# Will this change to a Trainium2 kernel pass its check?

The kernel runs 3 model parts in a row (wan, longf, mobilellm) on the 8 cores of one Trainium2 chip. It is written with Tile and Bass and kept as a source tree under src/, which a build step joins into one file. The check builds it, runs it in the instruction-level simulator with the race detector on, and compares the outputs with a reference. The source before the change passes.

## The change

~~~diff
--- a/src/common/consts.py
+++ b/src/common/consts.py
@@ -5,7 +5,7 @@
 def bufs(stages):
     last = stages[-1]
     return [
-        Buf("tables", (128, 2, 128), F32, stages[0], stages[1]),
+        Buf("tables", (128, 2, 128), F32, stages[0], "w_att"),
         Buf("ident", (128, 128), BF16, stages[0], last),
         Buf("turn", (128, 128), BF16, stages[0], last),
         Buf("half", (128, 128), BF16, stages[0], last),
--- a/src/longf/layer.py
+++ b/src/longf/layer.py
@@ -13,7 +13,8 @@
     x = a["l_x"]
     half = lambda v, t: v[:, :, TILE * t:TILE * t + TILE]
     z = [sublayer.start_sum(ctx, half(x, t), "b_o") for t in range(2)]
-    play((qkv.project(ctx), None), (beside, None))
+    project = qkv.project(ctx)
+    play((project, 1), (beside, 1), (project, 1), (beside, 1), (project, None), (beside, None))
     net.land(ctx.halo_k, nc.tensor)
     mix, x1, hid = ([a.next(n) for _ in range(2)] for n in ("l_mix", "l_x1", "l_hid"))
     look = attention.attend(ctx, mix)
--- a/src/mobilellm/sublayer.py
+++ b/src/mobilellm/sublayer.py
@@ -82,5 +82,5 @@
         cols = slice(WIDTH * c, WIDTH * c + WIDTH)
         nc.vector.tensor_add(y[:, cols], x1[:, cols], got[:, 0, :])
         done(c)
-    yield from share_and_add(ctx, "m_down", "m_part", "m_in_d", 3, product, finish, add)
+    yield from share_and_add(ctx, "m_down", "m_part", "m_in_d", 3, product, finish, add, lag=1)
 
--- a/src/schedule.py
+++ b/src/schedule.py
@@ -26,14 +26,14 @@
     arena = Arena(sbuf, [*ring_bufs(stages, "w_cross"), *consts.bufs(stages), *wan_plan.bufs(), *longf_plan.bufs(stages[0]), *mobilellm_plan.bufs(stages[0])], stages)
     ctx = Ctx(nc, tc, ins, outs, arena, Banks(psum))
     ctx.net, ctx.rank, ctx.tables = Net(tc), nc.partition_id(), Tables(nc)
-    ctx.stream = Stream(tc, arena, wan_plan.loads(ins) + longf_plan.loads(ins) + mobilellm_plan.loads(ins), "w_up.4")
+    ctx.stream = Stream(tc, arena, wan_plan.loads(ins, ctx.rank) + longf_plan.loads(ins) + mobilellm_plan.loads(ins), "w_up.4")
     holds = [nc.dram_tensor(f"y{i}_hold", shape, BF16) for i, shape in enumerate(([1024, 1536], [640, 768]))]
     with tc.manual_schedule():
         ctx.consts = consts.Consts(ctx)
         handed = []
-        wan.run(ctx, lambda c: (longf_qkv.halo_buffers(c), mobilellm.clear_first(c)), lambda: (longf_start.fetches(ctx), mobilellm_start.fetches(ctx)),
+        rest = wan.run(ctx, lambda c: (longf_qkv.halo_buffers(c), mobilellm.clear_first(c)), lambda: (longf_start.fetches(ctx), mobilellm_start.fetches(ctx)),
                 chain(longf.prepare(ctx), mobilellm.prepare(ctx)), lambda: handed.append(longf_handover.send(ctx)))
-        longf.run(ctx, handed[0], wan_output.rows(ctx), lambda: handed.append(mobilellm_handover.send_columns(ctx)))
+        longf.run(ctx, handed[0], chain(rest, wan_output.rows(ctx)), lambda: handed.append(mobilellm_handover.send_columns(ctx)))
         longf_output.rows(ctx)
         rows = mobilellm_handover.send_rows(ctx)
         h = mobilellm_handover.columns(ctx, handed[1])
--- a/src/wan/layer.py
+++ b/src/wan/layer.py
@@ -7,33 +7,34 @@
     clear_first(ctx)
     start.inputs(ctx)
     ctx.stream.ahead(3)
-    start.source_vectors(ctx)
     start.vectors(ctx)
     ctx.stream.ahead(4)
     start.memory_rows(ctx)
-    ctx.stream.ahead(3)
+    start.source_vectors(ctx)
+    ctx.stream.ahead(1)
     start.more_vectors(ctx)
     fetch_more()
     ctx.consts.cast()
     mod.activate(ctx)
+    mod.condition(ctx)
+    part, res = mod.own_part(ctx, ["w_mod_a"]), [a.next("x0h") for _ in range(2)]
     for t in range(2):
         ln1.stats(ctx, t)
-    mod.condition(ctx)
-    part = mod.own_part(ctx)
-    for t in range(2):
-        ln1.normalize(ctx, t)
-        next(part)
-    res = [a.next("x0h") for _ in range(2)]
-    ln1.residual(ctx, 0, res[0])
+    ln1.normalize(ctx, 0)
     drain(part)
-    sent = mod.post(ctx)
+    ln1.normalize(ctx, 1)
     start.products(ctx)
-    start.source_products(ctx)
-    start.rotary(ctx)
-    ln1.residual(ctx, 1, res[1])
-    mod.land(ctx, sent)
+    drain(mod.land(ctx, 0, ctx.nc.tensor))
     ln1.modulate(ctx)
     return res
+def after_keys(ctx, res):
+    start.rotary(ctx)
+    yield
+    for t in range(2):
+        ln1.residual(ctx, t, res[t])
+        yield
+    start.source_products(ctx)
+    yield
 def keys(ctx):
     a, nc, vec = ctx.arena, ctx.nc, ctx.vecs["early"]
     sq, sums = a.next("sq"), []
@@ -72,17 +73,20 @@
     yield from source.project(ctx)
     ctx.source_sent = source.send(ctx)
 def before_out(ctx):
-    mod.biases(ctx)
-    yield
+    yield from mod.own_part(ctx, ["w_mod_b.0", "w_mod_b.1"])
     yield from source.finish(ctx, ctx.source_sent)
     ctx.net.retire("source", ctx.nc.vector)
+    yield from mod.land(ctx, 24, ctx.nc.tensor)
+    mod.biases(ctx)
     yield
 def run(ctx, clear_first, fetch_more, prepare, half_done):
     a, net, nc = ctx.arena, ctx.net, ctx.nc
     ctx.k_in, ctx.v_in, ctx.sums = [a.next("k_in") for _ in range(3)], [a.next("v_in") for _ in range(3)], {}
     res = begin(ctx, clear_first, fetch_more)
-    k, v = keys(ctx), values(ctx)
-    play((k, HEADS + 2), (v, 2), (k, None), (v, None), (queries(ctx), None), (source_positions(ctx), None))
+    k, v, small = keys(ctx), values(ctx), after_keys(ctx, res)
+    play((k, 1), (small, 1), (k, HEADS + 1), (small, 1), (v, 2), (k, None), (v, None), (small, 1), (queries(ctx), None), (small, None))
+    ctx.stream.hold(net, ctx.arrivals[-1])
+    drain(source_positions(ctx))
     ctx.vecs["wan"].turn(TURN)
     proj.query_scale(ctx, "q", ctx.q_sums, a["qstat"], a["qstat_in"], a["rq"])
     pieces = before_out(ctx)
@@ -97,15 +101,16 @@
     play((look, 3))
     for t in ctx.arrivals[3:]:
         net.land(t, nc.tensor)
-    play((look, 4), (pieces, 1), (look, 3), (out[0], 1), (look, 1), (out[0], 1), (look, 1), (out[0], 1), (look, 1), (out[0], 1), (look, 1),
-         (out[0], 1), (look, 1), (out[0], 1), (pieces, 1), (look, None), (out[0], 1), (pieces, 1), (query[0], 1))
+    play((look, 2), (pieces, 1), (look, 1), (pieces, 2), (look, 1), (pieces, 1), (look, 1), (pieces, 1), (look, 1), (pieces, 2), (look, 1), (pieces, 2),
+         (look, 1), (pieces, None), (out[0], 1), (look, 1), (out[0], 1), (look, 1), (out[0], 1), (look, 1), (out[0], 1), (look, 1),
+         (out[0], 1), (look, 1), (out[0], 1), (look, None), (out[0], 1), (query[0], 1))
     for name in ("k_near", "k_far", "k_hop", "v_near", "v_far", "v_hop"):
         net.retire(name, nc.tensor)
     mix2, xb2 = [a.next("mixT") for _ in range(2)], [a.next("x2") for _ in range(2)]
     seek = [cross.attend(ctx, t, cq[t], stat[t], stat_in[t], rc[t], mix2[t]) for t in range(2)]
     out2 = [reduce.attention_out(ctx, t, "w_co", mix2[t], xb2[t], "in_co", res=xb[t], bias_row=2) for t in range(2)]
     norm = [ffn.norm(ctx, t, xb2[t]) for t in range(2)]
-    play((query[0], 1), (pieces, None), (out[1], 1), (query[0], 2), (out[1], 1), (query[0], 1), (out[1], 1), (seek[0], 1), (out[1], 1), (seek[0], 3),
+    play((query[0], 1), (out[1], 1), (query[0], 2), (out[1], 1), (query[0], 1), (out[1], 1), (seek[0], 1), (out[1], 1), (seek[0], 3),
          (out[1], 1), (seek[0], 1), (out[1], 1), (seek[0], 1), (out[1], 1), (query[1], 1), (seek[0], 1), (query[1], 2), (seek[0], None),
          (out2[0], 1), (query[1], 1), (out2[0], 1), (query[1], 1), (out2[0], 1), (seek[1], 1), (out2[0], 1),
          (seek[1], 3), (out2[0], 1), (seek[1], 1), (out2[0], 1), (seek[1], 1), (out2[0], 1), (norm[0], 1), (seek[1], 1), (norm[0], 1),
@@ -115,5 +120,7 @@
     play((up[0], 3), (out2[1], 1), (up[0], 1), (out2[1], 1), (up[0], 1), (out2[1], 1), (norm[1], 1), (up[0], 1), (norm[1], 1),
          (ffn.halve(ctx, 0, xb2[0]), None), (up[0], 1), (norm[1], 1), (up[0], 1), (norm[1], None), (up[0], None), (ffn.halve(ctx, 1, xb2[1]), None), (prepare, 1),
          (up[1], 3), (prepare, 1), (up[1], 3), (prepare, None), (up[1], None))
-    drain(ffn.down(ctx, half_done))
+    down = ffn.down(ctx, half_done)
+    play((down, 6))
+    return down
 
--- a/src/wan/mod.py
+++ b/src/wan/mod.py
@@ -14,37 +14,40 @@
     rows = ctx.arena["cond_rows"]
     ctx.tables.use(SILU)
     ctx.nc.scalar.activation(rows[:], rows[:], ACT.Silu)
-def own_part(ctx):
-    nc, a = ctx.nc, ctx.arena
-    cond, ps = a["condT"], ctx.banks.take((0,), (128, 9), F32)
-    for c in range(3):
-        w = ctx.stream.get(f"w_mod.{c}", shape=(12, 384))
+def own_part(ctx, slots):
+    nc, a, n = ctx.nc, ctx.arena, 3 * len(slots)
+    cond, ps, own, rows = a["condT"], ctx.banks.take((0,), (128, n), F32), a.next("mod_own"), a.next("mod_rows")
+    for c, slot in enumerate(slots):
+        w = ctx.stream.get(slot, shape=(12, 384))
         for j in range(3):
             accumulate(nc, ps[:, 3 * c + j:3 * c + j + 1],
                        [(w[:, k, 128 * j:128 * j + 128], cond[:, k:k + 1]) for k in range(KT)])
-        yield
-    nc.vector.tensor_add(a["mod_own"][:], ps[:], ctx.vecs["b_mod"].col("b_mod", 0, 9))
-    ps = ctx.banks.take((1,), (9, 128), F32)
-    nc.tensor.transpose(ps[:], a["mod_own"][:], ctx.consts.exact[:])
-    nc.vector.tensor_copy(a["mod_rows"][:], ps[:])
     yield
-def post(ctx):
-    dst, src = ctx.arena["mods_rows"], ctx.arena["mod_rows"]
-    return ctx.net.post("mod", lambda r: [Send(q, dst[9 * r:9 * r + 9, :], src[:], 8) for q in range(RANKS)], [dst], [src])
-def land(ctx, t):
-    nc, a = ctx.nc, ctx.arena
-    ctx.net.land(t, nc.tensor)
-    ps = ctx.banks.take((1,), (128, 72), F32)
-    nc.tensor.transpose(ps[:], a["mods_rows"][:], ctx.consts.exact[:72, :72])
-    nc.vector.tensor_copy(a["mods"][:], ps[:])
-    for i in range(2):
-        nc.vector.tensor_scalar(a["mod_plus"][:, i, :], mod(ctx, 3 * i + 1, 0, KT), 1.0, None, op0=ALU.add)
+    nc.vector.tensor_copy(own[:, 0:n], ps[:])
+    yield
+    ps = ctx.banks.take((0,), (n, 128), F32)
+    nc.tensor.transpose(ps[:], own[:, 0:n], ctx.consts.exact[:])
+    yield
+    nc.vector.tensor_copy(rows[0:n], ps[:])
+    dst = a.next("mods_rows")
+    ctx.mod_sent = n, dst, ctx.net.post(f"mod{n}", lambda r: [Send(q, dst[n * r:n * r + n, :], rows[0:n], 8) for q in range(RANKS)], [dst], [rows])
+    yield
+def land(ctx, at, engine):
+    nc, a, (n, rows, t) = ctx.nc, ctx.arena, ctx.mod_sent
+    ctx.net.land(t, engine)
+    ps = ctx.banks.take((0,), (128, RANKS * n), F32)
+    nc.tensor.transpose(ps[:], rows[0:RANKS * n], ctx.consts.exact[:RANKS * n, :RANKS * n])
+    yield
+    nc.vector.tensor_add(a["mods"][:, at:at + RANKS * n], ps[:], ctx.vecs["b_mod"].col("b_mod", at, RANKS * n))
+    i = 0 if at == 0 else 1
+    nc.vector.tensor_scalar(a["mod_plus"][:, i, :], mod(ctx, 3 * i + 1, 0, KT), 1.0, None, op0=ALU.add)
+    ctx.net.retire(f"mod{n}", nc.vector)
+    yield
 def biases(ctx):
     nc, a, vec = ctx.nc, ctx.arena, ctx.vecs["wan"]
     for i, (k, b) in enumerate(((2, "b_o"), (5, "b_down"))):
         nc.vector.scalar_tensor_tensor(a["mod_bias"][:, i, :], mod(ctx, k, 0, KT), 0.5, vec.col(b, 0, KT), op0=ALU.mult, op1=ALU.mult)
     nc.vector.tensor_scalar(a["mod_bias"][:, 2, :], vec.col("b_co", 0, KT), 0.5, None, op0=ALU.mult)
-    ctx.net.retire("mod", nc.vector)
 def mod(ctx, i, k=0, n=1):
     a = 12 * i + k
     return ctx.arena["mods"][:, a:a + n]
--- a/src/wan/plan.py
+++ b/src/wan/plan.py
@@ -1,3 +1,4 @@
+from concourse import bass
 from src.common.arena import Buf
 from src.common.stream import Load, tall
 from src.common.types import BF16, F32
@@ -6,16 +7,16 @@
 def bufs():
     s = "w_start"
     return [
-        Buf("cond_rows", (12, 128), BF16, s, s), Buf("condT", (128, 12), BF16, s, s),
-        Buf("b_vrows", (16, 128), BF16, s, s), Buf("b_vcols", (128, 16), F32, s, s),
+        Buf("cond_rows", (12, 128), BF16, s, s), Buf("condT", (128, 12), BF16, s, "w_att"),
+        Buf("b_vrows", (72, 128), BF16, s, s), Buf("b_vcols", (128, 72), F32, s, "w_att"),
         Buf("e_vrows", (24, 128), BF16, s, "w_mod"), Buf("e_vcols", (128, 24), F32, s, "w_q"),
         Buf("w_vrows", (96, 128), BF16, s, "w_mem"), Buf("w_vcols", (128, 96), F32, s, "w_down"),
         Buf("s_vrows", (8, 128), BF16, s, "w_mod"), Buf("s_vcols", (128, 8), F32, s, "w_mem"),
         Buf("bg", (128, 12), F32, s, "w_q"), Buf("gg", (128, 2), F32, s, "w_mem"), Buf("bg_source", (128, 2), F32, s, "w_mem"),
-        Buf("mod_own", (128, 9), F32, s, "w_mod"), Buf("mod_rows", (9, 128), F32, s, "w_att"),
-        Buf("mods_rows", (72, 128), F32, s, "w_mod"), Buf("mods", (128, 72), F32, s, "w_down"),
+        Buf("mod_own", (128, 6), F32, s, "w_att", copies=2), Buf("mod_rows", (6, 128), F32, s, "w_att", copies=2),
+        Buf("mods_rows", (48, 128), F32, s, "w_att", copies=2), Buf("mods", (128, 72), F32, s, "w_down"),
         Buf("mod_plus", (128, 2, KT), F32, s, "w_up"), Buf("mod_bias", (128, 3, KT), F32, s, "w_down"),
-        Buf("x_rows", (128, 2, 1536), BF16, s, "w_mod"), Buf("n_rows", (128, 2, 1536), BF16, s, "w_mod"),
+        Buf("x_rows", (128, 2, 1536), BF16, s, "w_q"), Buf("n_rows", (128, 2, 1536), BF16, s, "w_mod"),
         Buf("bn", (128, 2, 3, 6), F32, s, s), Buf("mv", (128, 2, 2), F32, s, s),
         Buf("nT", (128, 2, KT, 128), BF16, s, "w_mod"),
         Buf("mem_rows", (128, 2, 1536), BF16, s, "w_mem"), Buf("memT", (128, KT, MEM), BF16, "w_q", "w_mem"),
@@ -23,7 +24,7 @@
         Buf("ck_sq", (128, 2, MEM), BF16, "w_mem", "w_mem"), Buf("ck_sum", (1, MEM), F32, "w_mem", "w_att"), Buf("ck_sums", (8, MEM), F32, s, "w_att"),
         Buf("x0h", (128, KT, 128), BF16, s, "w_cross", copies=2), Buf("x2h", (128, 2, KT, 128), BF16, "w_up", "w_down"),
         Buf("hT", (128, 2, KT, 128), BF16, "w_mod", "w_q"),
-        Buf("cs_rows", (128, 2, 2, 64), BF16, s, "w_mod"), Buf("cs_twice", (128, 2, 2, 128), BF16, s, "w_mod"),
+        Buf("cs_rows", (128, 2, 2, 64), BF16, s, "w_kv"), Buf("cs_twice", (128, 2, 2, 128), BF16, s, "w_kv"),
         Buf("cosT", (128, T), F32, s, "w_q"), Buf("sinT", (128, T), F32, s, "w_q"),
         Buf("xg", (128, 2, T), BF16, "w_kv", "w_q", copies=3), Buf("sq", (128, 6, T), BF16, "w_kv", "w_q"),
         Buf("t1", (128, 2, T), F32, "w_kv", "w_q", copies=2), Buf("t3", (128, 2, T), F32, "w_kv", "w_kv", copies=3),
@@ -53,17 +54,18 @@
         Buf("x3T", (128, KT, T), BF16, "w_down", "l_qkv"), Buf("x3b", (128, 8, 6, 32), BF16, "w_down", "l_att"),
         Buf("y_rows", (128, 2, 1536), BF16, "w_out", "m_out"),
     ]
-def loads(ins):
-    out = []
+def loads(ins, rank):
+    out = [Load("w_mod_a", ((0, 128, (12, 384)), None, tall(ins["wan_w_mod"], bass.ds(rank * 384, 384))))]
     def tall12(w, c, n=384):
         out.append(Load(f"{w}.{c}", ((0, 128, (12, n)), None, tall(ins["wan_" + w], slice(384 * c, 384 * c + n)))))
-    for c in range(3):
-        tall12("w_mod", c)
     for w in ("w_k", "w_v", "w_q"):
         for c in range(2):
             tall12(w, c)
     out.append(Load("w_ckv", ((0, 128, (12, 192)), None, tall(ins["wan_w_ck"], slice(0, 192))),
                     ((12 * 192, 128, (12, 192)), None, tall(ins["wan_w_cv"], slice(0, 192)))))
+    for c in range(2):
+        at = bass.ds(rank * 768 + 3072 + 384 * c, 384)
+        out.append(Load(f"w_mod_b.{c}", ((0, 128, (12, 384)), None, tall(ins["wan_w_mod"], at))))
     for w in ("w_o", "w_cq", "w_co"):
         for c in range(2):
             if w == "w_cq":
--- a/src/wan/specs.py
+++ b/src/wan/specs.py
@@ -1,7 +1,6 @@
 SIDE, GROUP, ALL = "hbm", ("core_a", "core_b"), ("core_a", "core_b", "hbm")
 def specs():
-    out = {"wan_x": (GROUP, None), "wan_cos": (GROUP, None), "wan_sin": (GROUP, None),
-           "wan_w_mod": (None, ALL), "wan_b_mod": (ALL,)}
+    out = {"wan_x": (GROUP, None), "wan_cos": (GROUP, None), "wan_sin": (GROUP, None)}
     for n in ("q", "k", "v", "cq"):
         out[f"wan_w_{n}"], out[f"wan_b_{n}"] = (None, SIDE), (SIDE,)
     out["wan_w_ck"] = out["wan_w_cv"] = (None, ALL)
~~~

## Review

The change moves loads, stages, waits and engine order in src/wan, src/longf, src/mobilellm, src/common/consts.py and src/schedule.py. The hazards of memory start in src/common/arena.py. How does Arena place a Buf, and how long does it live?

~~~text
$ cat -n src/common/arena.py | sed -n '1,69p'
1	from dataclasses import dataclass
2	from concourse import bass, mybir
3	BANK = 2048
4	LIMIT = 212_800
5	@dataclass(frozen=True)
6	class Buf:
7	    name: str
8	    shape: tuple
9	    dtype: object
10	    first: str
11	    last: str
12	    copies: int = 1
13	    @property
14	    def slot_bytes(self):
15	        n = 1
16	        for d in self.shape[1:]:
17	            n *= d
18	        return -(-n * mybir.dt.size(self.dtype) // 32) * 32
19	    @property
20	    def bytes(self):
21	        return self.slot_bytes * self.copies
22	def place(bufs, stages):
23	    at = {s: i for i, s in enumerate(stages)}
24	    span = {b.name: (at[b.first], at[b.last]) for b in bufs}
25	    long = lambda b: 1 + span[b.name][1] - span[b.name][0]
26	    for key in (lambda b: -b.bytes * long(b), lambda b: -b.bytes * long(b) ** 2, lambda b: -b.bytes * long(b) ** 0.5,
27	                lambda b: (-long(b), -b.bytes), lambda b: -b.bytes, lambda b: (span[b.name][0], -b.bytes)):
28	        placed, lost = _lowest(sorted(bufs, key=key), span)
29	        if not lost:
30	            return placed
31	    raise AssertionError(f"SBUF plan: no room for {lost}")
32	def _lowest(bufs, span):
33	    placed = {}
34	    for b in bufs:
35	        lo, hi = span[b.name]
36	        assert lo <= hi, b.name
37	        taken = sorted((placed[o.name], placed[o.name] + o.bytes) for o in bufs
38	                       if o.name in placed and span[o.name][0] <= hi and lo <= span[o.name][1])
39	        off = 0
40	        for a, z in taken:
41	            if off + b.bytes <= a:
42	                break
43	            off = max(off, z)
44	        if off + b.bytes > LIMIT:
45	            return placed, b.name
46	        placed[b.name] = off
47	    return placed, None
48	class Arena:
49	    def __init__(self, pool, bufs, stages):
50	        self.pool, self.bufs = pool, {b.name: b for b in bufs}
51	        assert len(self.bufs) == len(bufs), "two buffers of one name"
52	        self.offsets, self.made, self.turn = place(bufs, stages), {}, {}
53	    def __getitem__(self, name):
54	        if name not in self.made:
55	            self.made[name] = self.next(name)
56	        return self.made[name]
57	    def next(self, name):
58	        b = self.bufs[name]
59	        turn = self.turn[name] = self.turn.get(name, -1) + 1
60	        off = self.offsets[name] + b.slot_bytes * (turn % b.copies)
61	        return self.pool.tile(list(b.shape), b.dtype, name=f"{name}_{turn}", offset=off)
62	class Banks:
63	    def __init__(self, pool):
64	        self.pool, self.turn, self.count = pool, {}, 0
65	    def take(self, ring, shape, dtype):
66	        turn = self.turn[ring] = self.turn.get(ring, -1) + 1
67	        self.count += 1
68	        bank = ring[turn % len(ring)]
69	        return self.pool.tile(list(shape), dtype, name=f"ps{self.count}", offset=bank * BANK)
~~~

src/wan/plan.py also imports from src/common/stream.py. How does Stream place loads in ring slots, and what do ahead and get do?

~~~text
$ cat -n src/common/stream.py | sed -n '1,51p'
1	from src.common.arena import Buf
2	from src.common.types import BF16
3	SLOT = 4608
4	SLOTS, MORE = 10, 3
5	def ring_bufs(stages, more_from):
6	    return [Buf("ring", (128, SLOT), BF16, stages[0], stages[-1], copies=SLOTS), Buf("ring_more", (128, SLOT), BF16, more_from, stages[-1], copies=MORE)]
7	class Load:
8	    def __init__(self, name, *parts):
9	        self.name, self.parts = name, parts
10	    def issue(self, tc, slot, sem):
11	        with tc.tile_critical(done={(sem, 16 * len(self.parts)): [slot]}):
12	            for where, cols, src in self.parts:
13	                dst = view(slot, *where)
14	                tc.nc.sync.dma_start(out=dst if cols is None else dst[:, :, cols], in_=src).then_inc(sem, 16)
15	class Stream:
16	    def __init__(self, tc, arena, loads, grow_at):
17	        self.tc, self.arena, self.loads = tc, arena, list(loads)
18	        self.issued, self.slots = 0, {}
19	        self.sems = [tc.alloc_semaphore(f"ring{i}") for i in range(SLOTS + MORE)]
20	        self.order, turn = [], 0
21	        names = [load.name for load in self.loads]
22	        for n in range(len(names)):
23	            at = n - names.index(grow_at)
24	            joined = at >= 0 and at % (SLOTS + MORE) < MORE
25	            self.order.append(SLOTS + at % (SLOTS + MORE) if joined else turn % SLOTS)
26	            turn += not joined
27	    def ahead(self, n=1):
28	        for _ in range(min(n, len(self.loads) - self.issued)):
29	            load, place = self.loads[self.issued], self.order[self.issued]
30	            slot = self.arena.next("ring" if place < SLOTS else "ring_more")
31	            load.issue(self.tc, slot, self.sems[place])
32	            self.issued += 1
33	            self.slots[load.name] = slot
34	    def hold(self, net, t):
35	        here = net.local("held")
36	        with self.tc.tile_critical(done={(here, 1): []}):
37	            self.tc.nc.sync.wait_ge(t.line.recv, t.arrive)
38	            self.tc.nc.sync.nop().then_inc(here, 1)
39	    def get(self, name, off=0, parts=128, shape=None):
40	        while name not in self.slots:
41	            self.ahead()
42	        return view(self.slots[name], off, parts, shape)
43	def view(slot, off, parts, shape):
44	    n = 1
45	    for d in shape:
46	        n *= d
47	    assert off + n <= SLOT, (off, shape)
48	    flat = slot[0:parts, off:off + n]
49	    return flat if len(shape) == 1 else flat.rearrange("p (a b) -> p a b", a=shape[0])
50	def tall(src, cols):
51	    return src.rearrange("(k p) n -> p k n", p=128)[:, :, cols]
~~~

Arena lines 57-61 and Banks lines 65-69 place a new tile at a fixed offset; Stream.get lines 39-42 issues missing loads in order. In what order does begin in the old wan layer run its parts?

~~~text
$ cat -n src/wan/layer.py | sed -n '1,80p'
1	from src.common.order import drain, play
2	from src.wan import attention, cross, ffn, ln1, mod, proj, reduce, source, start
3	from src.wan.config import HEADS, T
4	from src.wan.proj import TURN
5	def begin(ctx, clear_first, fetch_more):
6	    a = ctx.arena
7	    clear_first(ctx)
8	    start.inputs(ctx)
9	    ctx.stream.ahead(3)
10	    start.source_vectors(ctx)
11	    start.vectors(ctx)
12	    ctx.stream.ahead(4)
13	    start.memory_rows(ctx)
14	    ctx.stream.ahead(3)
15	    start.more_vectors(ctx)
16	    fetch_more()
17	    ctx.consts.cast()
18	    mod.activate(ctx)
19	    for t in range(2):
20	        ln1.stats(ctx, t)
21	    mod.condition(ctx)
22	    part = mod.own_part(ctx)
23	    for t in range(2):
24	        ln1.normalize(ctx, t)
25	        next(part)
26	    res = [a.next("x0h") for _ in range(2)]
27	    ln1.residual(ctx, 0, res[0])
28	    drain(part)
29	    sent = mod.post(ctx)
30	    start.products(ctx)
31	    start.source_products(ctx)
32	    start.rotary(ctx)
33	    ln1.residual(ctx, 1, res[1])
34	    mod.land(ctx, sent)
35	    ln1.modulate(ctx)
36	    return res
37	def keys(ctx):
38	    a, nc, vec = ctx.arena, ctx.nc, ctx.vecs["early"]
39	    sq, sums = a.next("sq"), []
40	    def done(j, xg):
41	        t3 = a.next("t3")
42	        proj.rope(ctx, xg, lambda t1, t2: nc.vector.tensor_add(t3[:], t1[:], t2[:]))
43	        sums.append(t3)
44	    yield from proj.heads(ctx, "w_k", lambda k: a["hT"][:, :, k, :], lambda i: vec.col("g_kn", i), lambda i: a["bg"][:, 6 + i:7 + i],
45	                          lambda i: vec.col("b_k", i), sq, done)
46	    t = proj.post_key_sums(ctx, "kstat", sq, "kstat", "kstat_in")
47	    yield
48	    rk = a.next("rk")
49	    proj.key_scale(ctx, "kstat", t, "kstat", "kstat_in", rk)
50	    wide = rk[:].unsqueeze(1).broadcast_to([128, 2, T])
51	    for j in range(3):
52	        nc.vector.tensor_mul(a["k_own"][:, 2 * j:2 * j + 2, :], sums[j][:], wide)
53	    ctx.k_sent = ctx.net.gather("k", *ctx.k_in, a["k_own"])
54	    yield
55	def values(ctx):
56	    a = ctx.arena
57	    yield from proj.values(ctx, "w_v", lambda t, k: a["hT"][:, t, k, :], a["v_own"])
58	    ctx.v_sent = ctx.net.gather("v", *ctx.v_in, a["v_own"])
59	    yield
60	def queries(ctx):
61	    a, nc, vec = ctx.arena, ctx.nc, ctx.vecs["early"]
62	    sq = a.next("sq")
63	    def done(j, xg):
64	        proj.rope(ctx, xg, lambda t1, t2: nc.vector.tensor_add(a["qT"][:, 2 * j:2 * j + 2, :], t1[:], t2[:]))
65	    yield from proj.heads(ctx, "w_q", lambda k: a["hT"][:, :, k, :], lambda i: vec.col("g_qn", i), lambda i: a["bg"][:, i:i + 1],
66	                          lambda i: vec.col("b_q", i), sq, done)
67	    ctx.q_sums = proj.row_sums(ctx, TURN, "q", sq, a["qstat"], a["qstat_in"], [slice(0, 128), slice(128, 256)])
68	    ctx.arrivals = [*ctx.net.forward(ctx.k_sent), *ctx.net.forward(ctx.v_sent)]
69	    yield
70	def source_positions(ctx):
71	    yield from start.memory(ctx)
72	    yield from source.project(ctx)
73	    ctx.source_sent = source.send(ctx)
74	def before_out(ctx):
75	    mod.biases(ctx)
76	    yield
77	    yield from source.finish(ctx, ctx.source_sent)
78	    ctx.net.retire("source", ctx.nc.vector)
79	    yield
80	def run(ctx, clear_first, fetch_more, prepare, half_done):
~~~

Which tiles and stages does src/wan/plan.py give, and in which order are the loads listed?

~~~text
$ cat -n src/wan/plan.py | sed -n '1,80p'
1	from src.common.arena import Buf
2	from src.common.stream import Load, tall
3	from src.common.types import BF16, F32
4	from src.wan.config import FF_OWN, KT, MEM, T, UP_TILES
5	STAGES = ["w_start", "w_mod", "w_kv", "w_q", "w_mem", "w_att", "w_cross", "w_ln2", "w_up", "w_down", "w_out"]
6	def bufs():
7	    s = "w_start"
8	    return [
9	        Buf("cond_rows", (12, 128), BF16, s, s), Buf("condT", (128, 12), BF16, s, s),
10	        Buf("b_vrows", (16, 128), BF16, s, s), Buf("b_vcols", (128, 16), F32, s, s),
11	        Buf("e_vrows", (24, 128), BF16, s, "w_mod"), Buf("e_vcols", (128, 24), F32, s, "w_q"),
12	        Buf("w_vrows", (96, 128), BF16, s, "w_mem"), Buf("w_vcols", (128, 96), F32, s, "w_down"),
13	        Buf("s_vrows", (8, 128), BF16, s, "w_mod"), Buf("s_vcols", (128, 8), F32, s, "w_mem"),
14	        Buf("bg", (128, 12), F32, s, "w_q"), Buf("gg", (128, 2), F32, s, "w_mem"), Buf("bg_source", (128, 2), F32, s, "w_mem"),
15	        Buf("mod_own", (128, 9), F32, s, "w_mod"), Buf("mod_rows", (9, 128), F32, s, "w_att"),
16	        Buf("mods_rows", (72, 128), F32, s, "w_mod"), Buf("mods", (128, 72), F32, s, "w_down"),
17	        Buf("mod_plus", (128, 2, KT), F32, s, "w_up"), Buf("mod_bias", (128, 3, KT), F32, s, "w_down"),
18	        Buf("x_rows", (128, 2, 1536), BF16, s, "w_mod"), Buf("n_rows", (128, 2, 1536), BF16, s, "w_mod"),
19	        Buf("bn", (128, 2, 3, 6), F32, s, s), Buf("mv", (128, 2, 2), F32, s, s),
20	        Buf("nT", (128, 2, KT, 128), BF16, s, "w_mod"),
21	        Buf("mem_rows", (128, 2, 1536), BF16, s, "w_mem"), Buf("memT", (128, KT, MEM), BF16, "w_q", "w_mem"),
22	        Buf("ck_part", (128, 2, MEM), BF16, "w_mem", "w_att"), Buf("cv_part", (128, 2, 192), BF16, "w_mem", "w_att"),
23	        Buf("ck_sq", (128, 2, MEM), BF16, "w_mem", "w_mem"), Buf("ck_sum", (1, MEM), F32, "w_mem", "w_att"), Buf("ck_sums", (8, MEM), F32, s, "w_att"),
24	        Buf("x0h", (128, KT, 128), BF16, s, "w_cross", copies=2), Buf("x2h", (128, 2, KT, 128), BF16, "w_up", "w_down"),
25	        Buf("hT", (128, 2, KT, 128), BF16, "w_mod", "w_q"),
26	        Buf("cs_rows", (128, 2, 2, 64), BF16, s, "w_mod"), Buf("cs_twice", (128, 2, 2, 128), BF16, s, "w_mod"),
27	        Buf("cosT", (128, T), F32, s, "w_q"), Buf("sinT", (128, T), F32, s, "w_q"),
28	        Buf("xg", (128, 2, T), BF16, "w_kv", "w_q", copies=3), Buf("sq", (128, 6, T), BF16, "w_kv", "w_q"),
29	        Buf("t1", (128, 2, T), F32, "w_kv", "w_q", copies=2), Buf("t3", (128, 2, T), F32, "w_kv", "w_kv", copies=3),
30	        Buf("kstat", (128, T), F32, "w_kv", "w_q"), Buf("kstat_in", (128, T), F32, s, "w_kv"),
31	        Buf("rk", (128, T), F32, "w_kv", "w_att", copies=2),
32	        Buf("qstat", (128, 2), F32, s, "w_down"), Buf("qstat_in", (128, 2), F32, s, "w_down"), Buf("rq", (128, 2), F32, s, "w_down"),
33	        Buf("ck", (128, 6, MEM), BF16, s, "w_ln2"), Buf("cv", (128, 2, 768), BF16, s, "w_ln2"),
34	        Buf("k_own", (128, 6, T), BF16, "w_kv", "w_att"), Buf("k_in", (128, 6, T), BF16, s, "w_att", copies=3),
35	        Buf("v_own", (128, 2, 768), BF16, "w_kv", "w_att"), Buf("v_in", (128, 2, 768), BF16, s, "w_att", copies=3),
36	        Buf("qT", (128, 6, T), BF16, "w_q", "w_att"),
37	        Buf("p", (128, 1024), BF16, "w_att", "w_ln2", copies=3),
38	        Buf("pT", (128, 8, 128), BF16, "w_att", "w_ln2", copies=2),
39	        Buf("st", (128, 8), F32, s, "w_down", copies=6),
40	        Buf("mixT", (128, 6, 128), BF16, "w_att", "w_up", copies=2),
41	        Buf("x1", (128, KT, 128), BF16, "w_att", "w_ln2", copies=2), Buf("x2", (128, KT, 128), BF16, "w_cross", "w_up", copies=2),
42	        Buf("part", (128, 4, 128), BF16, "w_att", "w_down", copies=6),
43	        Buf("in_o", (128, 4, 128), BF16, "w_q", "w_cross", copies=6),
44	        Buf("in_co", (128, 4, 128), BF16, "w_att", "w_up", copies=6),
45	        Buf("in_down", (128, 4, 128), BF16, "w_ln2", "w_down", copies=6),
46	        Buf("cqT", (128, 6, 128), BF16, "w_att", "w_ln2", copies=2), Buf("csq", (128, 6, 128), BF16, "w_att", "w_cross", copies=1),
47	        Buf("cstat", (128, 1), F32, s, "w_down", copies=2), Buf("cstat_in", (128, 1), F32, s, "w_down", copies=2),
48	        Buf("rc", (128, 1), F32, s, "w_down", copies=2),
49	        Buf("mean", (128, 128), F32, "w_ln2", "w_up", copies=2), Buf("rstd", (128, 128), F32, "w_ln2", "w_up", copies=2),
50	        Buf("sq2", (128, KT, 128), BF16, "w_ln2", "w_up"),
51	        Buf("h2T", (128, 2, KT, 128), BF16, "w_ln2", "w_up"),
52	        Buf("hid", (128, UP_TILES, T), BF16, "w_up", "w_down"),
53	        Buf("x3T", (128, KT, T), BF16, "w_down", "l_qkv"), Buf("x3b", (128, 8, 6, 32), BF16, "w_down", "l_att"),
54	        Buf("y_rows", (128, 2, 1536), BF16, "w_out", "m_out"),
55	    ]
56	def loads(ins):
57	    out = []
58	    def tall12(w, c, n=384):
59	        out.append(Load(f"{w}.{c}", ((0, 128, (12, n)), None, tall(ins["wan_" + w], slice(384 * c, 384 * c + n)))))
60	    for c in range(3):
61	        tall12("w_mod", c)
62	    for w in ("w_k", "w_v", "w_q"):
63	        for c in range(2):
64	            tall12(w, c)
65	    out.append(Load("w_ckv", ((0, 128, (12, 192)), None, tall(ins["wan_w_ck"], slice(0, 192))),
66	                    ((12 * 192, 128, (12, 192)), None, tall(ins["wan_w_cv"], slice(0, 192)))))
67	    for w in ("w_o", "w_cq", "w_co"):
68	        for c in range(2):
69	            if w == "w_cq":
70	                tall12(w, c)
71	            else:
72	                out.append(Load(f"{w}.{c}", ((0, 128, (6, 768)), None, tall(ins["wan_" + w], slice(768 * c, 768 * c + 768)))))
73	    for c in range(6):
74	        tall12("w_up", c, min(384, FF_OWN - 384 * c))
75	    down = ins["wan_w_down"]
76	    for c in range(6):
77	        cols = slice(256 * c, 256 * c + 256)
78	        out.append(Load(f"w_down.{c}", ((0, 128, (17, 256)), None, tall(down[0:17 * 128, :], cols)),
79	                        ((17 * 256, 64, (256,)), None, down[17 * 128:FF_OWN, cols])))
80	    return out
~~~

The tiles of src/wan/start.py move against one another in the change: source_vectors comes later in begin, and rotary becomes the first step of after_keys, played after the first step of keys. Which tiles does each start function read and write, and which banks and engines does it use?

~~~text
$ cat -n src/wan/start.py | sed -n '1,48p'
1	from src.common.fetch import fetch
2	from src.common.transpose import rows_to_cols
3	from src.common.vectors import Vectors
4	from src.wan.config import KT
5	RING = (4, 5, 6, 7)
6	def inputs(ctx):
7	    nc, a, ins = ctx.nc, ctx.arena, ctx.ins
8	    fetch(ctx, nc.sync, "cond", [(a["cond_rows"][:], ins["wan_cond"].rearrange("o (t p) -> (o t) p", p=128))], [a["cond_rows"]])
9	    x = a["x_rows"]
10	    fetch(ctx, nc.scalar, "x", [(x[:, t, :], ins["wan_x"][128 * t:128 * t + 128, :]) for t in range(2)], [x])
11	    ctx.vecs["b_mod"] = Vectors(ctx, "b_", [("b_mod", ins["wan_b_mod"])], nc.scalar)
12	def vectors(ctx):
13	    ctx.vecs["early"] = Vectors(ctx, "e_", [(n, ctx.ins["wan_" + n]) for n in ("b_q", "b_k", "g_qn", "g_kn")], ctx.nc.scalar)
14	    a = ctx.arena
15	    fetch(ctx, ctx.nc.scalar, "cs", [(a["cs_rows"][:, i], ctx.ins[n].rearrange("(t p) e -> p t e", p=128)) for i, n in enumerate(("wan_cos", "wan_sin"))], [a["cs_rows"]])
16	def source_vectors(ctx):
17	    ctx.vecs["source"] = Vectors(ctx, "s_", [(n, ctx.ins["wan_" + n]) for n in ("b_ck", "g_ckn", "g_cqn")], ctx.nc.scalar)
18	def more_vectors(ctx):
19	    names = ["b_cq", "b_v", "b_cv", "b_o", "b_co", "b_down", "b_up"]
20	    ctx.vecs["wan"] = Vectors(ctx, "w_", [(n, ctx.ins["wan_" + n]) for n in names], ctx.nc.sync)
21	def products(ctx):
22	    v = ctx.vecs["early"]
23	    v.turn(RING)
24	    ctx.nc.vector.tensor_mul(ctx.arena["bg"][:, 0:12], v.col("b_q", 0, 12), v.col("g_qn", 0, 12))
25	def source_products(ctx):
26	    nc, a, v = ctx.nc, ctx.arena, ctx.vecs["source"]
27	    v.turn(RING)
28	    nc.vector.tensor_mul(a["gg"][:], v.col("g_ckn", 0, 2), v.col("g_cqn", 0, 2))
29	    nc.vector.tensor_mul(a["bg_source"][:], v.col("b_ck", 0, 2), a["gg"][:])
30	def rotary(ctx):
31	    nc, a = ctx.nc, ctx.arena
32	    rows, twice = a["cs_rows"], a["cs_twice"]
33	    for i in range(2):
34	        dup = twice[:, i].rearrange("p t (e two) -> p t e two", two=2)
35	        nc.gpsimd.tensor_copy(dup, rows[:, i].unsqueeze(3).broadcast_to([128, 2, 64, 2]))
36	    for i in range(2):
37	        out = a[("cosT", "sinT")[i]]
38	        for t in range(2):
39	            rows_to_cols(ctx, RING, twice[:, i, t, :], 1, lambda k0, n, ps: nc.vector.tensor_copy(out[:, 128 * t:128 * t + 128], ps[:, 0, :]))
40	def memory_rows(ctx):
41	    rows = ctx.arena["mem_rows"]
42	    fetch(ctx, ctx.nc.sync, "mem", [(rows[:], ctx.ins["wan_mem"].rearrange("(t p) d -> p t d", p=128))], [rows])
43	def memory(ctx):
44	    nc, a = ctx.nc, ctx.arena
45	    for t in range(2):
46	        cols = a["memT"][:, :, 128 * t:128 * t + 128]
47	        rows_to_cols(ctx, RING, a["mem_rows"][:, t], KT, lambda k0, n, ps: nc.scalar.copy(cols[:, k0:k0 + n, :], ps[:, :, :]), 6)
48	        yield
~~~

start.py line 27 shows source_products turning s_vrows, which plan.py line 13 keeps only to w_mod, while the change runs it after keys. Hazards: s_vrows bytes reused in w_kv; bank 0 shared around own_part. When does Vectors read its rows, and on which engines?

~~~text
$ cat -n src/common/vectors.py | sed -n '1,28p'
1	from src.common.fetch import fetch
2	from src.common.types import BF16
3	class Vectors:
4	    def __init__(self, ctx, prefix, vectors, engine):
5	        self.ctx, self.rows, self.cols, self.at, self.n = ctx, ctx.arena[prefix + "vrows"], ctx.arena[prefix + "vcols"], {}, 0
6	        pairs = []
7	        for name, v in vectors:
8	            size = v.shape[0]
9	            full, rest = divmod(size, 128)
10	            a = self.at[name] = self.n
11	            if full:
12	                pairs.append((self.rows[a:a + full, :], v[0:full * 128].rearrange("(t p) -> t p", p=128)))
13	            if rest:
14	                pairs.append((self.rows[a + full:a + full + 1, 0:rest], v[full * 128:size].rearrange("(t p) -> t p", t=1)))
15	            self.n += full + bool(rest)
16	        assert self.n <= 128, (prefix, self.n)
17	        ctx.nc.vector.memset(self.rows[:], 0.0)
18	        fetch(ctx, engine, prefix + "vec", pairs, [self.rows])
19	    def turn(self, ring):
20	        nc, n = self.ctx.nc, self.n
21	        ps = self.ctx.banks.take(ring, (128, 128), BF16)
22	        nc.tensor.transpose(ps[:, :n], self.rows[:n, :], self.ctx.consts.ident[:n, :n])
23	        nc.vector.tensor_copy(self.cols[:, :n], ps[:, :n])
24	    def col(self, name, i=0, n=1):
25	        a = self.at[name] + i
26	        return self.cols[:, a:a + n]
27	def wide(cols, n):
28	    return cols.unsqueeze(2).broadcast_to([cols.shape[0], cols.shape[1], n])
~~~

Vectors allocates rows at construction (line 5), clears and fetches them (17-18), and reads them on the tensor engine only in turn (line 22), so the rows must hold until turn. The change also puts late uses of bank 0 between steps of attention. The bank hazard needs the rings of the steps that run between pieces. Which banks does the wan attention hold across its yields, and is bank 0 one of them?

~~~text
$ cat -n src/wan/attention.py | sed -n '1,35p'
1	from src.common.matmul import accumulate
2	from src.common.order import pipeline
3	from src.common.softmax import divide, exponents, flip
4	from src.common.types import F32
5	from src.common.vectors import wide
6	from src.wan.config import HEADS, T
7	S, TR, AV = (4, 6), (3,), (2,)
8	def attend(ctx, keys, values, mix):
9	    nc, a, vec = ctx.nc, ctx.arena, ctx.vecs["wan"]
10	    q, rq, ps, p, pT, st, out = a["qT"], a["rq"], {}, {}, {}, {}, {}
11	    def scores(u):
12	        t, i = divmod(u, HEADS)
13	        ps[u] = ctx.banks.take(S, (128, 1024), F32)
14	        for b, k in enumerate(keys):
15	            nc.tensor.matmul(ps[u][:, T * b:T * b + T], q[:, i, 128 * t:128 * t + 128], k[:, i, :], start=True, stop=True)
16	    def weights(u):
17	        t = u // HEADS
18	        p[u], st[u] = a.next("p"), a.next("st")
19	        exponents(ctx, ps[u][:], p[u][:], st[u], rq[:, t:t + 1])
20	    def turn(u):
21	        divide(ctx, p[u][:], st[u])
22	        pT[u] = a.next("pT")
23	        flip(ctx, TR, p[u][:], [(128 * b, 128) for b in range(8)], pT[u][:], nc.vector.tensor_copy if u % 3 == 2 else nc.scalar.copy)
24	    def sums(u):
25	        t, i = divmod(u, HEADS)
26	        g, j = divmod(i, 4)
27	        if j == 0:
28	            out[g] = ctx.banks.take(AV, (128, 4, 128), F32)
29	        accumulate(nc, out[g][:, j, :], [(v[:, 128 * i:128 * i + 128], pT[u][:, b, :]) for b, v in enumerate(values)])
30	    def keep(u):
31	        t, i = divmod(u, HEADS)
32	        if i in (3, 5):
33	            g, n = i // 4, i % 4 + 1
34	            nc.vector.tensor_add(mix[t][:, 4 * g:4 * g + n, :], out[g][:, 0:n, :], wide(vec.col("b_v", 4 * g, n), 128))
35	    yield from pipeline(2 * HEADS, (0, scores), (1, weights), (2, turn), (4, keep), (3, sums))
~~~

Bank 0 is not in wan/attention.py line 7. layer.py's new play would run source_products after queries. How do proj.heads and values yield, and which tiles and banks do they hold across yields?

~~~text
$ cat -n src/wan/proj.py | sed -n '1,67p'
1	from src.common.matmul import accumulate, parts
2	from src.common.norms import column_sums, rsqrt
3	from src.common.types import ACT, ALU, F32
4	from src.wan.config import D, EPS, HEADS, KT, SCALE, T
5	ACC, TURN = (0, 1, 2, 3), (4, 5, 6, 7)
6	def heads(ctx, weight, src, gain, bias_gain, bias, sq, done):
7	    nc, late = ctx.nc, None
8	    for i in range(HEADS):
9	        w = ctx.stream.get(f"{weight}.{i // 3}", shape=(12, 384))
10	        at = 128 * (i % 3)
11	        ps = ctx.banks.take(ACC, (128, T), F32)
12	        pieces = len(src(0).shape) - 1
13	        accumulate(nc, ps[:] if pieces == 1 else parts(ps[:], 2), [(w[:, k, at:at + 128], src(k)) for k in range(KT)])
14	        if i % 2 == 0:
15	            xg = ctx.arena.next("xg")
16	        nc.scalar.activation(xg[:, i % 2, :], ps[:], ACT.Identity, bias=bias_gain(i), scale=gain(i))
17	        nc.scalar.activation(sq[:, i, :], ps[:], ACT.Square, bias=bias(i))
18	        if late is not None:
19	            done(*late)
20	        late = (i // 2, xg) if i % 2 else None
21	        yield
22	    done(*late)
23	    yield
24	def rope(ctx, xg, emit):
25	    nc, a = ctx.nc, ctx.arena
26	    cos, sin = (a[n][:].unsqueeze(1).broadcast_to([128, 2, T]) for n in ("cosT", "sinT"))
27	    t1, t2 = a.next("t1"), a.next("t1")
28	    nc.vector.tensor_mul(t1[:], xg[:], cos)
29	    ps = ctx.banks.take(TURN, (128, 2, T), F32)
30	    for j in range(2):
31	        nc.tensor.matmul(ps[:, j, :], ctx.consts.turn[:], xg[:, j, :], start=True, stop=True)
32	    nc.vector.tensor_mul(t2[:], ps[:], sin)
33	    emit(t1, t2)
34	def post_key_sums(ctx, name, sq, stat, stat_in):
35	    nc, a = ctx.nc, ctx.arena
36	    ps = ctx.banks.take(ACC, (128, T), F32)
37	    column_sums(ctx, ps[:], [sq[:, i, :] for i in range(HEADS)])
38	    nc.scalar.copy(a[stat][:], ps[:])
39	    return ctx.net.swap(name, a[stat_in], a[stat])
40	def key_scale(ctx, name, t, stat, stat_in, out):
41	    nc, a = ctx.nc, ctx.arena
42	    ctx.net.land(t, nc.vector)
43	    nc.vector.tensor_add(out[:], a[stat][:], a[stat_in][:])
44	    ctx.net.retire(name, nc.vector)
45	    rsqrt(ctx, out[:], out[:], D, EPS)
46	def row_sums(ctx, ring, name, sq, stat, stat_in, tokens):
47	    nc = ctx.nc
48	    ps = ctx.banks.take(ring, (128, len(tokens)), F32)
49	    for j, tok in enumerate(tokens):
50	        accumulate(nc, ps[:, j:j + 1], [(sq[:, i, tok], ctx.consts.ones[:, 0:1]) for i in range(HEADS)])
51	    nc.vector.tensor_copy(stat[:], ps[:])
52	    return ctx.net.swap(name, stat_in, stat)
53	def query_scale(ctx, name, t, stat, stat_in, out):
54	    nc = ctx.nc
55	    ctx.net.land(t, nc.vector)
56	    nc.vector.tensor_add(out[:], stat[:], stat_in[:])
57	    ctx.net.retire(name, nc.vector)
58	    rsqrt(ctx, out[:], out[:], D, EPS, factor=SCALE)
59	def values(ctx, weight, src, out):
60	    nc = ctx.nc
61	    for c in range(2):
62	        w = ctx.stream.get(f"{weight}.{c}", shape=(12, 384))
63	        for t in range(2):
64	            ps = ctx.banks.take(ACC, (128, 384), F32)
65	            accumulate(nc, ps[:], [(src(t, k), w[:, k, :]) for k in range(KT)])
66	            nc.scalar.copy(out[:, t, 384 * c:384 * c + 384], ps[:])
67	            yield
~~~

proj.py and src/wan/layer.py give the steps of keys and values. By arena.py 22-47, mem_rows likely ends at byte 116736, where k_own, from w_kv, takes 3072 bytes; s_vrows, to w_mod, likely lies at 116992 inside it. keys writes k_own before source_products turns s_vrows. What does Tile do with an access to a tile whose bytes a newer tile has taken?

~~~text
$ grep -rnE '(?i)released|overlap|stale|use.after|offset=' docs
(library or docs, not printed)
~~~

The search pointed to docs/trainium-docs/programming-models/02-tile.md lines 48 to 56, which say that tiles placed by hand may overlap and that the first write of a tile gets a wait for earlier tiles on its bytes. What does that page say on using the older tile after the newer one is written?

~~~text
$ cat -n docs/trainium-docs/programming-models/02-tile.md | sed -n '20,80p'
(library or docs, not printed)
~~~

02-tile.md says at 48 that a first write waits for the last use of earlier tiles on its bytes, and at 62 to 63 it names compile-time deadlocks. So k_own would wait for the later turn of s_vrows. The offsets were worked with KT 12 and T 256. Which sizes does src/wan/config.py set?

~~~text
$ cat -n src/wan/config.py | sed -n '1,11p'
1	NAME = "wan"
2	D, T, MEM = 1536, 256, 256
3	KT = D // 128
4	HEADS, HD = 6, 128
5	OWN = HEADS * HD
6	FF, FF_OWN = 4480, 2240
7	UP_TILES = 18
8	EPS = 1e-6
9	SCALE = 0.088388348
10	KEYS = 1024
11	CHUNK = 3
~~~

src/wan/config.py sets the sizes used in the placement. Whether k_own is written ahead of the turn of s_vrows depends on how play counts steps. What do play, chain and drain in src/common/order.py do with a count and with None?

~~~text
$ cat -n src/common/order.py | sed -n '1,31p'
1	def drain(*stages):
2	    for s in stages:
3	        for _ in s:
4	            pass
5	def chain(*stages):
6	    for s in stages:
7	        yield from s
8	def play(*steps):
9	    for stage, n in steps:
10	        if n is None:
11	            drain(stage)
12	        for _ in range(n or 0):
13	            next(stage, None)
14	def along(main, *lanes):
15	    owed = [0.0] * len(lanes)
16	    for step, _ in enumerate(main):
17	        for n, (stage, first, rate) in enumerate(lanes):
18	            if step >= first:
19	                owed[n] += rate
20	            while owed[n] >= 1.0:
21	                owed[n] -= 1.0
22	                next(stage, None)
23	        yield
24	    for stage, _, _ in lanes:
25	        yield from stage
26	def pipeline(n, *steps):
27	    for i in range(n + max(skew for skew, _ in steps)):
28	        for skew, work in steps:
29	            if 0 <= i - skew < n:
30	                work(i - skew)
31	        yield
~~~

src/common/order.py fixes how play counts steps. How many banks one rows_to_cols call takes was not shown; no residual stands between queries and source_products. Does the check find the cycle between k_own and s_vrows?

## Verdict

1. The change moves source_products from begin to the fourth step of after_keys, after keys and queries; s_vrows stays at w_start to w_mod (plan.py 13).
2. Before, Vectors.turn (vectors.py 22) read s_vrows ahead of keys, so later tiles could reuse its bytes.
3. Placement by hand, not printed: ring takes 92160 bytes (10 x 9216); k_in, v_in (9216 each) and mem_rows (6144) likely end at 116736. k_own (w_kv to w_att, 3072) likely lies at 116736-119808; e_vrows then s_vrows (256 each) fill the same gap, s_vrows at 116992.
4. keys writes k_own on vector (layer.py 52) in its ninth step, before the new turn of s_vrows. By 02-tile.md line 48 that write waits for the last use of s_vrows.
5. queries takes ring 4-7 for three ropes (proj.py 29) and row_sums (48); the fifth take, turn, gets the first rope's bank. That bank waits for the vector product at proj.py 32, behind k_own on vector. The cycle closes: deadlock.
6. Closed: in before_out, attention (attention.py 7) leaves bank 0 alone and own_part ends before out[0].
7. Open: longf and mobilellm play order, later-stage placement, and input shapes in specs; these weigh less.

Forecast: deadlock.

## The check

~~~text
tile_stack_wan_longf_mobilellm.py: 52 modules, 1930 lines
E   concourse.bass_interp.DeadlockException: Deadlock detected!
E   Tile k_own_0_2064 (needed by I-2065, InstTensorTensor from src/wan/layer.py:53) is waiting for a slot of tag 'offset=116736 bytes=3072 bufs=1 align_bytes=32' of pool 'arena' (bufs=1); live tiles on the bytes of that tag's free slots: s_vrows_0_216.
E   Tile ps43_4083 (needed by I-4084, InstMatmult from src/common/vectors.py:22) is waiting for a slot of tag 'offset=12288 bytes=2048 bufs=1 align_bytes=32' of pool 'banks' (bufs=1); all of that tag's slots are held by ps36_3211.
E   If the tiles on a line above must be live at the same time, raise bufs= for their tag or give some of them another tag.
E   If tiles on the same bytes must be live at the same time, give one of them other bytes, for example with offset= or a larger ring window.
Core 0 deadlocked waiting for tile slot k_own_0_2064 (space=SB, bytes=393216, tag=Some("offset=116736 bytes=3072 bufs=1 align_bytes=32_arena_95")) in I-2065
Core 0 deadlocked waiting for tile slot ps43_4083 (space=PSUM, bytes=262144, tag=Some("offset=12288 bytes=2048 bufs=1 align_bytes=32_banks_98")) in I-4084
(cores stuck: [0]; every core's waits and its program are in check.log)
1 failed
~~~

## Finding the cause

The check confirmed the forecast cycle: k_own at offset 116736 with 3072 bytes waits for s_vrows_0_216, and the bank tile ps43 at vectors.py line 22 waits for ps36. The open question is whether s_vrows kept through w_q removes the cycle and lets the rest of the change run.

The message names k_own_0_2064, needed at src/wan/layer.py line 53, which waits for bytes 116736 to 119807, on some of which s_vrows is still live, and ps43, needed by the transpose at src/common/vectors.py line 22, which waits for ps36. The change put start.source_products in after_keys, whose fourth step runs after queries. Its turn is the last reader of s_vrows, yet src/wan/plan.py still ends s_vrows at w_mod, so arena.py may give its bytes to k_own, which begins at w_kv. The vector write of k_own waits for the turn; the turn wants the bank of the first rope of queries, likely released by the vector product at proj.py line 32, which stands behind k_own on that engine.

~~~diff
--- a/src/wan/plan.py
+++ b/src/wan/plan.py
@@ -11,7 +11,7 @@
         Buf("b_vrows", (72, 128), BF16, s, s), Buf("b_vcols", (128, 72), F32, s, "w_att"),
         Buf("e_vrows", (24, 128), BF16, s, "w_mod"), Buf("e_vcols", (128, 24), F32, s, "w_q"),
         Buf("w_vrows", (96, 128), BF16, s, "w_mem"), Buf("w_vcols", (128, 96), F32, s, "w_down"),
-        Buf("s_vrows", (8, 128), BF16, s, "w_mod"), Buf("s_vcols", (128, 8), F32, s, "w_mem"),
+        Buf("s_vrows", (8, 128), BF16, s, "w_q"), Buf("s_vcols", (128, 8), F32, s, "w_mem"),
         Buf("bg", (128, 12), F32, s, "w_q"), Buf("gg", (128, 2), F32, s, "w_mem"), Buf("bg_source", (128, 2), F32, s, "w_mem"),
         Buf("mod_own", (128, 6), F32, s, "w_att", copies=2), Buf("mod_rows", (6, 128), F32, s, "w_att", copies=2),
         Buf("mods_rows", (48, 128), F32, s, "w_att", copies=2), Buf("mods", (128, 72), F32, s, "w_down"),
~~~

With s_vrows kept through w_q, k_own and the other tiles of w_kv and w_q get other bytes, so the write of k_own no longer waits for the turn. The build likely completes and the run likely passes, with the new order of source_products kept.

~~~text
tile_stack_wan_longf_mobilellm.py: 52 modules, 1930 lines
Relative error of output 0 in the simulator: 4.532e-03
Relative error of output 1 in the simulator: 7.582e-03
Relative error of output 2 in the simulator: 7.756e-03
1 passed
~~~

## Why

The change moves start.source_products from begin to the last step of after_keys, behind queries, while src/wan/plan.py still ends s_vrows at w_mod. Tile's scheduler stopped the build: k_own, at offset 116736, waits for s_vrows, and the transpose of s_vrows at src/common/vectors.py line 22 waits for the bank of ps36. By the order of takes, ps36 is the first rope of queries; its vector product stands behind the write of k_own, which closes the cycle. With s_vrows kept to w_q, the only edit, the check passed. In these runs, s_vrows turned before keys and kept to w_mod held, turned after queries and kept to w_mod failed, and turned there but kept to w_q held.

Read before the verdict: src/common/arena.py:1-69, src/common/stream.py:1-51, src/wan/layer.py:1-80, src/wan/plan.py:1-80, src/wan/start.py:1-48, src/common/vectors.py:1-28, src/wan/attention.py:1-35, src/wan/proj.py:1-67, docs/trainium-docs/programming-models/02-tile.md:20-80, src/wan/config.py:1-11, src/common/order.py:1-31.
